# Will this change to a Trainium2 kernel pass its check?

The kernel runs 3 model parts in a row (pe, gru, lumina) on the 8 cores of one Trainium2 chip. It is written with Tile and Bass and kept as a source tree under src/, which a build step joins into one file. The check builds it, runs it in the instruction-level simulator with the race detector on, and compares the outputs with a reference. The source before the change passes.

## The change

~~~diff
--- a/src/common/lanes.py
+++ b/src/common/lanes.py
@@ -1,12 +1,13 @@
 from contextlib import contextmanager
-ENGINES = ("tensor", "vector", "scalar", "gpsimd")
+ENGINES = ("tensor", "vector", "scalar", "gpsimd", "sync")
 class Lanes:
     def __init__(self, kit, name):
         self.kit, self.name = kit, name
-        self.sems = {e: kit.tc.alloc_semaphore(f"{name}_{e}") for e in ENGINES}
+        self.sems = {e: kit.tc.alloc_semaphore(f"{name}_{e}") for e in ENGINES[:4]}
         self.count = dict.fromkeys(ENGINES, 0)
         self.seen = {(a, b): 0 for a in ENGINES for b in ENGINES}
         self.last, self.unmarked = {}, {e: set() for e in ENGINES}
+        self.extra = []
     @contextmanager
     def section(self):
         done = {}
@@ -15,6 +16,8 @@
             for tensor, marks in self.last.items():
                 for engine, n in marks.items():
                     done.setdefault((self.sems[engine], n), []).append(self.kit.arena.placed[tensor][:])
+            for key, tile in self.extra:
+                done.setdefault(key, []).append(tile[:])
             assert not any(self.unmarked.values()), f"unmarked at the end: {self.unmarked}"
     def _waits(self, engine, after):
         need = {}
@@ -52,6 +55,10 @@
     def pool(self, method, *args, after=(), mark=True, **kwargs):
         after = [*after, ("gpsimd", self.count["gpsimd"])]
         return self._emit("gpsimd", method, after, mark, (), args, kwargs)
+    def sp(self, method, *args, after=(), **kwargs):
+        for other, n in self._waits("sync", after):
+            self.kit.nc.sync.wait_ge(self.sems[other], n)
+        return getattr(self.kit.nc.sync, method)(*args, **kwargs)
     def group(self, out, pairs, after=(), **kwargs):
         pairs = list(pairs)
         for i, (lhsT, rhs) in enumerate(pairs):
--- a/src/common/stream.py
+++ b/src/common/stream.py
@@ -16,6 +16,15 @@
         with self.kit.tc.tile_critical(name=f"load{self.n}", done={(sem, 16): [tile[:]] for sem in sems}):
             for sem, (out, src) in zip(sems, pieces):
                 queue.dma_start(out=out, in_=src).then_inc(sem, 16)
+    def load_in(self, L, items, after):
+        n = 0
+        for tile, parts in items:
+            for part in parts:
+                for out, src in _pieces(*part):
+                    sem = self.ring[n]
+                    n += 1
+                    L.sp("dma_start", out=out, in_=src, after=after).then_inc(sem, 16)
+                    L.extra.append(((sem, 16), tile))
 def _pieces(out, src):
     if len(out.shape) < 3:
         return [(out, src)]
--- a/src/lumina/front.py
+++ b/src/lumina/front.py
@@ -3,7 +3,7 @@
 from src.common.warm import warm
 from src.gru import outputs as gru_outputs
 from src.gru.config import SEQ
-from src.lumina import attention, heads
+from src.lumina import attention, heads, load, modulate
 from src.lumina.config import DH, HEADS, KD, KX, OWN, SPLIT, T, TT
 class Front:
     def __init__(self, kit):
@@ -26,10 +26,13 @@
     kit.exchange.gather(lu.nall[:], kit.gru.n[:].rearrange("p k t -> p (k t)"), "R p c -> S p R c", hold=True)
 def run(kit):
     f = Front(kit)
+    gains, late = modulate.gains(f.L), load.late_weights(kit)
     with f.L.section():
         tail = gru_outputs.other_steps(f.L, kit, [f.psum[:, 3], f.psum[:, 4]])
         warm(f.L, f.psum[:, 5], kit.lumina.wqkv[:, 0, 0:512], 6)
+        f.gained = gains()
         heads.shape_input(f)
+        kit.stream.load_in(f.L, late, [f.ready[0]])
         heads.project(f)
         heads.rotate_and_root(f)
         heads.norm_and_turn(f)
--- a/src/lumina/heads.py
+++ b/src/lumina/heads.py
@@ -13,9 +13,9 @@
         out = f.hT[:, i].rearrange("p (i r j) -> p r i j", r=8, j=SEQ)
         g, s = gain[:, i : i + 1], shift[:, i : i + 1]
         if i % 3 == 2:
-            done = L.act("activation", out=out, in_=nall[:, i % KX], func=ACTF.Identity, bias=s, scale=g)
+            done = L.act("activation", out=out, in_=nall[:, i % KX], func=ACTF.Identity, bias=s, scale=g, after=f.gained)
         else:
-            done = L.dve("tensor_scalar", out=out, in0=nall[:, i % KX], scalar1=g, scalar2=s, op0=ALU.mult, op1=ALU.add)
+            done = L.dve("tensor_scalar", out=out, in0=nall[:, i % KX], scalar1=g, scalar2=s, op0=ALU.mult, op1=ALU.add, after=f.gained)
         f.ready.append(done)
 def project(f):
     L, w = f.L, f.kit.lumina.wqkv
--- a/src/lumina/modulate.py
+++ b/src/lumina/modulate.py
@@ -1,33 +1,44 @@
-from src.common.matmul import accumulate
 from src.common.names import ACTF, ALU, BF, F32, P
 from src.lumina.config import KD, MOD_TILES, MODS
-def silu_of_condition(kit):
-    nc, lu, arena = kit.nc, kit.lumina, kit.arena
-    lu.cols.turn(nc, arena.bank("lu_modbank", [P, 1024], BF), kit.const.ident)
-    cond = lu.cols.cols_of("cond")
-    work = arena.tile("lu_silu", [P, 3, KD], F32)
-    a, b, s = (work[:, i, :] for i in range(3))
-    nc.vector.tensor_scalar_min(a, cond, 0.0)
-    nc.vector.tensor_scalar_max(b, cond, 0.0)
-    nc.scalar.activation(out=a, in_=a, func=ACTF.Exp)
-    nc.scalar.activation(out=b, in_=b, func=ACTF.Exp, scale=-1.0)
-    nc.vector.tensor_tensor(out=b, in0=a, in1=b, op=ALU.add)
-    nc.vector.reciprocal(b, b)
-    nc.vector.tensor_tensor(out=s, in0=a, in1=b, op=ALU.mult)
-    lu.silu = arena.tile("lu_silub", [P, KD], BF)
-    nc.vector.tensor_tensor(out=lu.silu[:], in0=s, in1=cond, op=ALU.mult)
-def modulate(kit):
-    nc, lu, arena = kit.nc, kit.lumina, kit.arena
-    bank = arena.bank("lu_modbank", [P, MOD_TILES], F32)
-    for m in range(MOD_TILES):
-        accumulate(kit, bank[:, m : m + 1], ((lu.wmod[:, k, P * m : P * m + P], lu.silu[:, k : k + 1]) for k in range(KD)))
-    own = arena.tile("lu_modown", [P, MOD_TILES], F32)
-    nc.vector.tensor_tensor(out=own[:], in0=bank[:], in1=lu.cols.cols_of("b_mod"), op=ALU.add)
-    lu.mods = arena.tile("lu_mods", [P, 8, MOD_TILES], F32)
-    kit.exchange.gather(lu.mods[:], own[:], "R p m -> S p R m")
-    lu.more = arena.tile("lu_more", [P, 2, KD], F32)
-    for i, m in enumerate((1, 4)):
-        nc.vector.tensor_scalar_add(lu.more[:, i, :], mod(kit, m), 1.0)
+class Modulation:
+    def __init__(self, kit, L):
+        arena = kit.arena
+        self.kit, self.L, self.m = kit, L, 0
+        self.work = arena.tile("lu_silu", [P, 3, KD], F32)
+        self.silu = arena.tile("lu_silub", [P, KD], BF)
+        self.own = arena.tile("lu_modown", [P, MOD_TILES], F32)
+    def silu_of_condition(self, bank, after):
+        L, cols = self.L, self.kit.lumina.cols
+        turned = L.turn(bank[:, : cols.n], cols.rows[:], after=after, mark=True)
+        read = L.dve("tensor_copy", out=cols.cols[:], in_=bank[:, : cols.n], after=[turned])
+        cond = cols.cols_of("cond")
+        a, b, s = (self.work[:, i, :] for i in range(3))
+        low = L.dve("tensor_scalar_min", a, cond, 0.0, after=[read])
+        high = L.dve("tensor_scalar_max", b, cond, 0.0)
+        low = L.act("activation", out=a, in_=a, func=ACTF.Exp, after=[low])
+        high = L.act("activation", out=b, in_=b, func=ACTF.Exp, scale=-1.0, after=[high])
+        mark = L.dve("tensor_tensor", out=b, in0=a, in1=b, op=ALU.add, after=[low, high])
+        mark = L.dve("reciprocal", b, b, after=[mark])
+        mark = L.dve("tensor_tensor", out=s, in0=a, in1=b, op=ALU.mult, after=[mark])
+        self.ready = L.dve("tensor_tensor", out=self.silu[:], in0=s, in1=cond, op=ALU.mult, after=[mark])
+        return read
+    def piece(self, bank, n, after):
+        w = self.kit.lumina.wmod
+        for m in range(self.m, self.m + n):
+            pairs = [(w[:, k, P * m : P * m + P], self.silu[:, k : k + 1]) for k in range(KD)]
+            self.mark = self.L.group(bank[:, m : m + 1], pairs, after=[self.ready, *after])
+        self.m += n
+    def finish(self, bank):
+        assert self.m == MOD_TILES
+        return self.L.dve("tensor_tensor", out=self.own[:], in0=bank, in1=self.kit.lumina.cols.cols_of("b_mod"), op=ALU.add, after=[self.mark])
+    def gather(self):
+        lu = self.kit.lumina
+        lu.mods = self.kit.arena.tile("lu_mods", [P, 8, MOD_TILES], F32)
+        self.kit.exchange.gather(lu.mods[:], self.own[:], "R p m -> S p R m")
+def gains(L):
+    lu = L.kit.lumina
+    lu.more = L.kit.arena.tile("lu_more", [P, 2, KD], F32)
+    return lambda: [L.dve("tensor_scalar_add", lu.more[:, i, :], mod(L.kit, m), 1.0) for i, m in enumerate((1, 4))]
 def mod(kit, m):
     assert 0 <= m < MODS
     return kit.lumina.mods[:].rearrange("p r i -> p (r i)")[:, KD * m : KD * m + KD]
--- a/src/lumina/plan.py
+++ b/src/lumina/plan.py
@@ -2,7 +2,7 @@
 from src.common.lay import lay, lay_banks
 from src.lumina.config import D, DH, FF, HEADS, KD, KF, KX, MOD_TILES, OWN, QKV, T
 BUFS = [
-    *lay(54 * KB, ("lu_wmod", KD * MOD_TILES * 128 * 2, "setup", "lu_mod")),
+    *lay(54 * KB, ("lu_wmod", KD * MOD_TILES * 128 * 2, "setup", "pe_attn")),
     *lay(
         86 * KB,
         ("lu_wqkv", KD * QKV * 2, "gru_drive", "lu_qkv"),
@@ -19,7 +19,7 @@
         ("lu_yT", KD * OWN * 2, "lu_out", "lu_out"),
         ("lu_mix", 8 * 2 * OWN * 2, "lu_qkv", "lu_swap"),
     ),
-    *lay(22 * KB, ("lu_wgu", KD * 2 * FF * 2, "gru_steps", "lu_ffn")),
+    *lay(22 * KB, ("lu_wgu", KD * 2 * FF * 2, "lu_enter", "lu_ffn")),
     *lay(
         196 * KB,
         ("lu_nall", 8 * KX * OWN * 2, "gru_drive", "lu_qkv"),
@@ -63,7 +63,6 @@
     *lay(189 * KB + 512, ("lu_sums", KD * OWN * 4, "lu_out", "lu_out")),
 ]
 BANKS = [
-    *lay_banks(2, ("lu_modbank", 1, "lu_mod", "lu_mod")),
     *lay_banks(0, ("lu_front", 8, "lu_qkv", "lu_attn")),
     *lay_banks(0, ("lu_back", 4, "lu_oproj", "lu_spread")),
     *lay_banks(0, ("lu_mlp", 5, "lu_ffn", "lu_ffn"), ("lu_mlp2", 3, "lu_ffn", "lu_ffn")),
--- a/src/memory.py
+++ b/src/memory.py
@@ -3,7 +3,7 @@
 from src.lumina import plan as lumina_plan
 from src.pe import plan as pe_plan
 STAGES = (
-    "setup pe_norm pe_qkv pe_attn lu_mod pe_swap pe_oproj pe_up pe_down pe_out gru_drive gru_steps gru_out "
+    "setup pe_norm pe_qkv pe_attn pe_swap pe_oproj pe_up pe_down pe_out gru_drive gru_steps gru_out "
     "lu_enter lu_qkv lu_attn lu_swap lu_oproj lu_spread lu_ffn lu_reduce lu_out"
 ).split()
 CONSTANTS = lay(
@@ -22,13 +22,13 @@
     ("pe_low", 2 * 8, "pe_norm", "pe_attn"),
     ("pe_inv", 2 * 16, "pe_norm", "pe_attn"),
     ("pe_bias", 3 * 4, "pe_norm", "pe_attn"),
-    ("lu_rows", 256, "setup", "lu_mod"),
-    ("lu_cols", 21 * 4, "setup", "lu_mod"),
-    ("lu_silu", 3 * 12 * 4, "setup", "lu_mod"),
-    ("lu_silub", 12 * 2, "setup", "lu_mod"),
-    ("lu_modown", 9 * 4, "lu_mod", "pe_swap"),
+    ("lu_rows", 256, "setup", "pe_attn"),
+    ("lu_cols", 21 * 4, "setup", "pe_attn"),
+    ("lu_silu", 3 * 12 * 4, "setup", "pe_attn"),
+    ("lu_silub", 12 * 2, "setup", "pe_attn"),
+    ("lu_modown", 9 * 4, "setup", "pe_swap"),
     ("lu_mods", 72 * 4, "setup", "lu_out"),
-    ("lu_more", 24 * 4, "lu_mod", "lu_out"),
+    ("lu_more", 24 * 4, "lu_enter", "lu_out"),
     ("lu_root", 2 * 24, "lu_qkv", "lu_qkv"),
     ("lu_trig", 2 * 2 * 32 * 2, "setup", "gru_steps"),
     ("lu_gains", 2 * 64 * 2, "setup", "gru_steps"),
--- a/src/pe/ffn.py
+++ b/src/pe/ffn.py
@@ -1,18 +1,31 @@
 from src.common.names import ACTF, ALU, P
 from src.pe.config import FF, KD, KF
+FIRST = 6
 def up(b):
     L, pe = b.L, b.kit.pe
     b.gelu = []
     part = FF // 4
     scaled = L.dve("tensor_tensor", out=pe.bias_down[:], in0=pe.cols.cols_of("b_down"), in1=pe.cols.cols_of("ls_m"), op=ALU.mult)
-    for m in range(KF):
+    slots = [b.banks.take() for _ in range(FIRST)]
+    for k in range(KD):
+        for m, (slot, bank, free) in enumerate(slots):
+            w, at = pe.wup[P * m // part], P * m % part
+            flags = dict(start=k == 0, stop=k == KD - 1, after=[b.h2_ready[k], *free], mark=k == KD - 1)
+            mark = L.pe("matmul", bank, lhsT=w[:, k, at : at + P], rhs=b.h2[:, k, :], **flags)
+            if k == KD - 1:
+                _gelu(b, m, slot, bank, mark)
+    for m in range(FIRST, KF):
         w, at = pe.wup[P * m // part], P * m % part
         slot, bank, free = b.banks.take()
-        mark = L.group(bank, ((w[:, k, at : at + P], b.h2[:, k, :]) for k in range(KD)), after=[*b.h2_ready, *free])
-        b.gelu.append(L.act("activation", out=b.hid[:, m], in_=bank, func=ACTF.Gelu_apprx_tanh, bias=pe.cols.col("b_up", m), after=[mark]))
-        b.banks.give(slot, b.gelu[-1])
-        if m < KD:
-            b.shifted = L.dve("tensor_scalar", out=pe.x1[:, m], in0=pe.x1[:, m], scalar1=pe.bias_down[:, m : m + 1], scalar2=None, op0=ALU.add, after=[scaled])
+        mark = L.group(bank, ((w[:, k, at : at + P], b.h2[:, k, :]) for k in range(KD)), after=free)
+        _gelu(b, m, slot, bank, mark)
+        if m - FIRST < KD:
+            x1 = pe.x1[:, m - FIRST]
+            b.shifted = L.dve("tensor_scalar", out=x1, in0=x1, scalar1=pe.bias_down[:, m - FIRST : m - FIRST + 1], scalar2=None, op0=ALU.add, after=[scaled])
+def _gelu(b, m, slot, bank, mark):
+    bias = b.kit.pe.cols.col("b_up", m)
+    b.gelu.append(b.L.act("activation", out=b.hid[:, m], in_=bank, func=ACTF.Gelu_apprx_tanh, bias=bias, after=[mark]))
+    b.banks.give(slot, b.gelu[-1])
 def down(b):
     L, pe = b.L, b.kit.pe
     part = KF // 8
--- a/src/pe/finish.py
+++ b/src/pe/finish.py
@@ -17,14 +17,13 @@
         self.free = [self.L.dve("tensor_copy", out=out, in_=self.bank[:HALF, :512], after=[mark])]
 def send(kit):
     pe = kit.pe
-    out = kit.outs[0][:, :].rearrange("(t s j) f -> s t j f", s=8, j=SPAN)
-    for t in range(TILES):
-        half, at = divmod(t * SPAN, HALF)
-        kit.nc.sync.dma_start(out=out[0, t], in_=pe.ytok[at : at + SPAN, half])
     pe.sent = ToRank0(kit, "pe", [2, HALF, D], "a p f -> p a f")
     pe.sent.send(pe.ytok[:])
 def store(kit):
     out = kit.outs[0][:, :].rearrange("(t s j) f -> s t j f", s=8, j=SPAN)
+    for t in range(TILES):
+        half, at = divmod(t * SPAN, HALF)
+        kit.nc.gpsimd.dma_start(out=out[0, t], in_=kit.pe.ytok[at : at + SPAN, half])
     def write(queue, parts):
         rows = parts.rearrange("s a (t j) f -> s (a t) j f", j=SPAN)
         for t in range(TILES):
--- a/src/pe/front.py
+++ b/src/pe/front.py
@@ -1,10 +1,12 @@
 from src.common.lanes import Lanes, Ring
 from src.common.names import BF, F32, P
+from src.lumina.modulate import Modulation
 from src.pe import attention, norm, qkv
 from src.pe.config import CHUNKS, D, HEADS, KD, SPAN, T, TILES
 UNITS = attention.UNITS
 EARLY = 1
 AHEAD = ((4, 3, 3, 3, 3), (3, 3, 3, 2, 2), (3, 3, 3, 2, 2), (2, 2, 1, 1, 1), (1, 1, 1, 1, 1), (0,) * 5)
+MOD_UNITS = (1, 2, 3)
 class Front:
     def __init__(self, kit):
         arena, pe = kit.arena, kit.pe
@@ -29,6 +31,8 @@
         self.smax = Ring([self.psum[:, 6], self.psum[:, 7]])
         self.free = {bank: [] for bank in range(8)}
         self.stats, self.evac = {}, {}
+        self.mod = Modulation(kit, self.L)
+        self.modbank = self.psum[:, 4, 300:309]
         self.projected, self.ready = {}, {}
         self.reduced, self.joined, self.row, self.exp, self.mixed, self.divided = {}, {}, {}, {}, {}, {}
     def bf16(self, bank):
@@ -45,11 +49,13 @@
         qkv.fold_norm(f)
         qkv.fill_rows(f)
         qkv.trig_tables(f)
+        f.free[4] = [f.mod.silu_of_condition(f.bf16(4), f.free[4])]
         todo = _maxima(f)
         _project(f, 0, turn=(2, 3, 4, 5), stats=(4, 5))
         _project(f, 1, turn=(6, 7, 8, 9), stats=(6, 7, 8, 9))
         _project(f, 2, todo=todo)
         _attend(f, todo)
+    return f.mod
 def _project(f, c, turn=(), todo=None, stats=()):
     turn = list(turn)
     for t in stats[::2]:
@@ -103,10 +109,14 @@
                 next(todo)
             if pair == 1 and u > 1 and u % HEADS:
                 attention.store(f, u - 2)
+            if u in MOD_UNITS and pair == 0:
+                f.mod.piece(f.modbank, 3, f.free[4])
             if u and pair >= 1:
                 attention.mix(f, u - 1, pair - 1)
         if u:
             attention.divide(f, u - 1)
+        if u == MOD_UNITS[-1]:
+            f.free[4] = [f.mod.finish(f.modbank)]
     for i in range(attention.unit(last)[4]):
         attention.mix(f, last, i)
     attention.divide(f, last)
--- a/src/pe/outproj.py
+++ b/src/pe/outproj.py
@@ -26,17 +26,11 @@
 def second_norm(b):
     L, pe = b.L, b.kit.pe
     centered, root = b.norm.center(2)
+    rstd = b.norm.rstd(1)
     b.h2_ready = []
-    half = KD // 2
-    gained = [L.dve("tensor_scalar_mul", b.c[:, k], b.c[:, k], pe.cols.col("g_m", k), after=[*centered, b.norm.squared]) for k in range(KD)]
-    for i in range(2):
-        here = slice(half * i, half * i + half)
-        mark = L.dve("tensor_tensor", out=b.c[:, here], in0=b.c[:, here], in1=b.norm.rstd(half), op=ALU.mult, after=[root, *gained])
-        for k in range(half * i, half * i + half):
-            bias = pe.cols.col("b_m", k)
-            if k % 4:
-                done = L.act("activation", out=b.h2[:, k], in_=b.c[:, k], func=ACTF.Identity, bias=bias, after=[mark])
-            else:
-                done = L.dve("tensor_scalar_add", b.h2[:, k], b.c[:, k], bias, after=[mark])
-            b.h2_ready.append(done)
+    for k in range(KD):
+        gain, bias = pe.cols.col("g_m", k), pe.cols.col("b_m", k)
+        c = b.c[:, k]
+        mark = L.dve("scalar_tensor_tensor", out=c, in0=c, scalar=gain, in1=rstd[:, 0], op0=ALU.mult, op1=ALU.mult, after=[root, *centered, b.norm.squared])
+        b.h2_ready.append(L.act("activation", out=b.h2[:, k], in_=c, func=ACTF.Identity, bias=bias, after=[mark]))
 
--- a/src/pe/qkv.py
+++ b/src/pe/qkv.py
@@ -25,7 +25,7 @@
 def join_bias(f):
     L, cols = f.L, f.kit.pe.cols
     bank = f.bf16(4)
-    turned = L.turn(bank[:, : cols.n], cols.rows[:], mark=True)
+    turned = L.turn(bank[:, : cols.n], cols.rows[:], after=f.free[4], mark=True)
     mark = L.dve("tensor_copy", out=cols.cols[:], in_=bank[:, : cols.n], after=[turned])
     for i, name in enumerate(("b_q", "b_k", "b_v")):
         done = L.dve("tensor_tensor", out=f.bias[:, i : i + 1], in0=f.psum[:, 5, i : i + 1], in1=cols.col(name), op=ALU.add, after=[mark, *f.free[5]])
--- a/src/schedule.py
+++ b/src/schedule.py
@@ -7,7 +7,6 @@
 from src.lumina import front as lu_front
 from src.lumina import load as lu_load
 from src.lumina import mlp as lu_mlp
-from src.lumina import modulate as lu_modulate
 from src.lumina import rope as lu_rope
 from src.pe import back as pe_back
 from src.pe import finish as pe_finish
@@ -29,15 +28,15 @@
     lu_load.small_loads(kit)
     kit.stream.load(lu_load.mod_weights(kit))
     kit.stream.load(pe_load.early_weights(kit))
-    pe_front.run(kit)
+    mod = pe_front.run(kit)
     kit.stream.load(pe_load.own_rows(kit, pid))
     kit.stream.load(pe_load.late_weights(kit))
     pe_outproj.swap(kit)
     pe_norm.own_residual(kit)
     gru_load.small_loads(kit)
     gru_drive.first_state(kit)
-    lu_modulate.silu_of_condition(kit)
-    lu_modulate.modulate(kit)
+    mod.gather()
+    kit.tc.no_sync_barrier()
     lu_load.trig_loads(kit)
     lu_rope.tables(kit)
     kit.stream.load(pe_load.up_weights(kit, "pe_wup2", 2))
@@ -47,7 +46,6 @@
     kit.stream.load(lu_load.early_weights(kit), depth=4)
     gru_run.run(kit)
     pe_finish.send(kit)
-    kit.stream.load(lu_load.late_weights(kit), depth=4)
 def lumina_layer(kit):
     lu_front.gather(kit)
     kit.tc.no_sync_barrier()
~~~

## Review

The diff moves the modulation into the section of src/pe/front.py, with modbank at self.psum[:, 4, 300:309] and the turn of the condition rows in bank 4. This read asks in which order the calls of run stand.

~~~text
$ cat -n src/pe/front.py | sed -n '1,80p'
1	from src.common.lanes import Lanes, Ring
2	from src.common.names import BF, F32, P
3	from src.pe import attention, norm, qkv
4	from src.pe.config import CHUNKS, D, HEADS, KD, SPAN, T, TILES
5	UNITS = attention.UNITS
6	EARLY = 1
7	AHEAD = ((4, 3, 3, 3, 3), (3, 3, 3, 2, 2), (3, 3, 3, 2, 2), (2, 2, 1, 1, 1), (1, 1, 1, 1, 1), (0,) * 5)
8	class Front:
9	    def __init__(self, kit):
10	        arena, pe = kit.arena, kit.pe
11	        self.kit, self.L = kit, Lanes(kit, "front")
12	        self.psum = arena.bank("pe_front", [P, 8, 512], F32)
13	        self.work = arena.tile("pe_stats", [P, TILES, 16], F32)
14	        nrm = arena.tile("pe_nrm", [P, 4, D], BF)
15	        self.nrm = Ring([nrm[:, i] for i in range(4)])
16	        self.hT = arena.tile("pe_hT", [P, KD, T], BF)
17	        self.raw = arena.tile("pe_raw", [P, 2, T], BF)
18	        turned = arena.tile("pe_turned", [P, 2, 2, 512], BF)
19	        self.turned = Ring([turned[:, i] for i in range(2)])
20	        self.bias = arena.tile("pe_bias", [P, 3], F32)
21	        self.cos, self.sin = arena.tile("pe_cos", [P, T], BF), arena.tile("pe_sin", [P, T], BF)
22	        self.pT = arena.tile("pe_pT", [P, 2, TILES, 512], BF)
23	        self.mixn = arena.tile("pe_mixn", [P, 2, 4, P], BF)
24	        self.small = arena.tile("pe_small", [P, 2, 4, 4], F32)
25	        self.low = arena.tile("pe_low", [P, 2, 4], BF)
26	        self.inverse = arena.tile("pe_inv", [P, 2, 4], F32)
27	        pe.mixT = arena.tile("pe_mixT", [P, 8, TILES, SPAN], BF)
28	        self.turn = Ring([self.bf16(0), self.bf16(1)])
29	        self.smax = Ring([self.psum[:, 6], self.psum[:, 7]])
30	        self.free = {bank: [] for bank in range(8)}
31	        self.stats, self.evac = {}, {}
32	        self.projected, self.ready = {}, {}
33	        self.reduced, self.joined, self.row, self.exp, self.mixed, self.divided = {}, {}, {}, {}, {}, {}
34	    def bf16(self, bank):
35	        return self.psum[:, bank].bitcast(BF)
36	def run(kit):
37	    f = Front(kit)
38	    qkv.head_tiles(f)
39	    with f.L.section():
40	        f.L.act("preload_act_table_set", "natural_log_exp_and_others", mark=False)
41	        norm.rows(f, (0, 1))
42	        norm.turn(f, 0)
43	        norm.turn(f, 1)
44	        norm.rows(f, (2, 3))
45	        qkv.fold_norm(f)
46	        qkv.fill_rows(f)
47	        qkv.trig_tables(f)
48	        todo = _maxima(f)
49	        _project(f, 0, turn=(2, 3, 4, 5), stats=(4, 5))
50	        _project(f, 1, turn=(6, 7, 8, 9), stats=(6, 7, 8, 9))
51	        _project(f, 2, todo=todo)
52	        _attend(f, todo)
53	def _project(f, c, turn=(), todo=None, stats=()):
54	    turn = list(turn)
55	    for t in stats[::2]:
56	        norm.rows(f, (t, t + 1))
57	    def between(n=2):
58	        if turn:
59	            norm.turn(f, turn.pop(0))
60	        for _ in range(n if todo else 0):
61	            next(todo)
62	    at, n = CHUNKS[c]
63	    for i in range(2):
64	        qkv.project(f, i, c)
65	        if (i, c) == (0, 0):
66	            qkv.join_bias(f)
67	        qkv.store_raw(f, i, c)
68	        between()
69	    for i in range(2):
70	        qkv.rotate(f, i, c)
71	        for t in range(n // P // 2):
72	            qkv.values(f, c, n // P // 2 * i + t)
73	            between(1 if n == 512 else 2)
74	    qkv.store_values(f, c)
75	    while turn:
76	        norm.turn(f, turn.pop(0))
77	def _maxima(f):
78	    for u in range(EARLY):
79	        for j in range(2):
80	            for i in range(4):
~~~

The lines show silu_of_condition would stand after trig_tables on line 47 and before join_bias on line 66; writers of bank 4 inside qkv and the later lines are not shown. From the join_bias hunk this read asks which banks fold_norm, join_bias, project and rotate use, and whether each sets or reads f.free[4].

~~~text
$ cat -n src/pe/qkv.py | sed -n '1,80p'
1	from src.common.names import ACTF, ALU, BF, P
2	from src.pe.config import CHUNKS, HEADS, KD, T, TILES
3	def head_tiles(f):
4	    L, pe, arena = f.L, f.kit.pe, f.kit.arena
5	    pe.q = [arena.tile("pe_q", [P, T], BF, h, HEADS) for h in range(HEADS)]
6	    pe.k = [arena.tile("pe_k", [P, T], BF, h, HEADS) for h in range(HEADS)]
7	    pe.v65 = arena.tile("pe_v65", [P, TILES, HEADS, 65], BF)
8	def fill_rows(f):
9	    L, pe = f.L, f.kit.pe
10	    for tile in (*pe.k, *pe.q):
11	        L.pool("memset", tile[64:P, :], 0.0)
12	    for tile in pe.k:
13	        L.pool("memset", tile[64:65, :], 1.0)
14	    f.filled = L.pool("memset", pe.v65[:, :, :, 64:65], 1.0)
15	def fold_norm(f):
16	    L, pe = f.L, f.kit.pe
17	    bank = f.psum[:, 5]
18	    f.weights = []
19	    for i, w in enumerate(pe.wqkv):
20	        mark = L.group(bank[:, i : i + 1], [(w[:, k, :], pe.first[:, 1, k : k + 1]) for k in range(KD)])
21	        gain = pe.first[:, 0, :, None].to_broadcast([P, KD, P])
22	        op = L.pool if i else L.dve
23	        f.weights.append(op("tensor_tensor", out=w[:], in0=w[:], in1=gain, op=ALU.mult, after=[mark]))
24	    f.free[5] = [mark]
25	def join_bias(f):
26	    L, cols = f.L, f.kit.pe.cols
27	    bank = f.bf16(4)
28	    turned = L.turn(bank[:, : cols.n], cols.rows[:], mark=True)
29	    mark = L.dve("tensor_copy", out=cols.cols[:], in_=bank[:, : cols.n], after=[turned])
30	    for i, name in enumerate(("b_q", "b_k", "b_v")):
31	        done = L.dve("tensor_tensor", out=f.bias[:, i : i + 1], in0=f.psum[:, 5, i : i + 1], in1=cols.col(name), op=ALU.add, after=[mark, *f.free[5]])
32	    f.free[4], f.free[5] = [mark], [done]
33	    f.biased = done
34	def wide_trig(kit):
35	    pe = kit.pe
36	    pe.wide = kit.arena.tile("pe_trig128", [P, 2, TILES, HEADS, 32, 2], BF)
37	    for i in range(2):
38	        for h in range(HEADS):
39	            for two in range(2):
40	                kit.nc.gpsimd.tensor_copy(out=pe.wide[:, i, :, h, :, two], in_=pe.trig[:, i])
41	def trig_tables(f):
42	    L, wide = f.L, f.kit.pe.wide
43	    for i, table in enumerate((f.cos, f.sin)):
44	        banks = f.psum[:, (6, 2)[i] : (6, 2)[i] + 2].rearrange("p b n -> p (b n)").bitcast(BF)
45	        for t in range(TILES):
46	            mark = L.turn(banks[:, P * t : P * t + P], wide[:, i, t].rearrange("p h i two -> p (h i two)"), mark=t == TILES - 1)
47	        src = banks[:, :T].rearrange("f (t p) -> f p t", p=P)
48	        f.trig = L.act("copy", out=table[:].rearrange("f (p t) -> f p t", t=TILES), in_=src, after=[mark])
49	        for bank in range(2):
50	            f.free[(6, 2)[i] + bank] = [f.trig]
51	    f.smax.free = [f.free[6], f.free[7]]
52	def project(f, i, c):
53	    at, n = CHUNKS[c]
54	    bank = f.psum[:, 2 + i]
55	    tiles = [f.evac[t] for t in range(at // P, (at + n) // P)]
56	    pairs = [(f.kit.pe.wqkv[i][:, k, :], f.hT[:, k, at : at + n]) for k in range(KD)]
57	    f.projected[i] = f.L.group(bank[:, :n], pairs, after=[*tiles, f.weights[i], *f.free[2 + i]])
58	def store_raw(f, i, c):
59	    at, n = CHUNKS[c]
60	    out, bias = f.raw[:, i, at : at + n], f.bias[:, i : i + 1]
61	    done = f.L.act("activation", out=out, in_=f.psum[:, 2 + i, :n], func=ACTF.Identity, bias=bias, after=[f.projected[i], f.biased])
62	    f.free[2 + i] = [done]
63	def rotate(f, i, c):
64	    L, pe = f.L, f.kit.pe
65	    at, n = CHUNKS[c]
66	    cols = slice(at, at + n)
67	    (raw,) = f.free[2 + i]
68	    slot, work, free = f.turned.take()
69	    straight, crossed = work[:, 0], work[:, 1]
70	    bank = f.psum[:, 4]
71	    mark = L.pe("matmul", bank[:, :n], lhsT=f.kit.const.turn[:], rhs=f.raw[:, i, cols], start=True, stop=True, after=[raw, *f.free[4]], mark=True)
72	    a = L.pool("tensor_tensor", out=straight[:, :n], in0=f.raw[:, i, cols], in1=f.cos[:, cols], op=ALU.mult, after=[raw, f.trig, *free])
73	    b = L.dve("tensor_tensor", out=crossed[:, :n], in0=bank[:, :n], in1=f.sin[:, cols], op=ALU.mult, after=[mark, f.trig, *free])
74	    f.free[4] = [b]
75	    for h, out in enumerate((pe.q, pe.k)[i]):
76	        rows = slice(64 * h, 64 * h + 64)
77	        done = L.dve("tensor_tensor", out=out[0:64, cols], in0=straight[rows, :n], in1=crossed[rows, :n], op=ALU.add, after=[a, b])
78	    f.turned.give(slot, done)
79	    f.ready[i, c] = done
80	def values(f, c, i):
~~~

The earlier lines of this file stopped at line 80, so the loop that the hunk changes was not shown. This read asks where pieces and finish stand among the matmuls of the attention.

~~~text
$ cat -n src/pe/front.py | sed -n '77,120p'
77	def _maxima(f):
78	    for u in range(EARLY):
79	        for j in range(2):
80	            for i in range(4):
81	                yield attention.scores_max(f, u, i, j)
82	    late = None
83	    for u, (c, _) in enumerate(UNITS):
84	        for n, (i, j) in enumerate((i, j) for i in range(CHUNKS[c][1] // P) for j in range(2 if u < EARLY else 0, 3)):
85	            if n == 3 and late is not None:
86	                yield attention.place_max(f, late)
87	                late = None
88	            yield attention.scores_max(f, u, i, j)
89	        attention.join_max(f, u)
90	        late = u
91	    yield attention.place_max(f, late)
92	    while True:
93	        yield None
94	def _attend(f, todo):
95	    f.scores = Ring([f.psum[:, 0:2], f.psum[:, 2:4]], [f.turn.free[0] + f.turn.free[1], f.free[2] + f.free[3]])
96	    last = len(UNITS) - 1
97	    for u in range(last + 1):
98	        while u not in f.row:
99	            next(todo)
100	        for pair in range(TILES // 2):
101	            attention.scores(f, u, pair)
102	            for _ in range(AHEAD[u][pair]):
103	                next(todo)
104	            if pair == 1 and u > 1 and u % HEADS:
105	                attention.store(f, u - 2)
106	            if u and pair >= 1:
107	                attention.mix(f, u - 1, pair - 1)
108	        if u:
109	            attention.divide(f, u - 1)
110	    for i in range(attention.unit(last)[4]):
111	        attention.mix(f, last, i)
112	    attention.divide(f, last)
113	    attention.store(f, last)
~~~

In qkv.py join_bias and rotate write bank 4 and hand f.free[4] on, and pieces would run in units 1 to 3 at pair 0. Banks of place_max, mix, divide and store are not shown. This read, from the calls on lines 86 to 113 of front.py, asks which of them write columns 300 to 308 of bank 4.

~~~text
$ cat -n src/pe/attention.py | sed -n '1,80p'
1	from src.common.names import ACTF, ALU, AX, P
2	from src.pe.config import CHUNKS, HEADS, SCALE, SPAN, TILES
3	UNITS = [(c, h) for c in (1, 2, 0) for h in range(HEADS)]
4	def unit(u):
5	    c, h = UNITS[u]
6	    at, n = CHUNKS[c]
7	    return c, h, at, n, n // P
8	def scores_max(f, u, i, j):
9	    L, pe = f.L, f.kit.pe
10	    c, h, at, n, tiles = unit(u)
11	    key, width = CHUNKS[j]
12	    slot, bank, free = f.smax.take()
13	    q = pe.q[h][:, at + P * i : at + P * i + P]
14	    mark = L.pe("matmul", bank[:, :width], lhsT=q, rhs=pe.k[h][:, key : key + width], start=True, stop=True, after=[f.ready[0, c], f.ready[1, j], f.filled, *free], mark=True)
15	    f.reduced[u] = L.dve("tensor_reduce", out=f.small[:, u % 2, i, j : j + 1], in_=bank[:, :width], axis=AX.X, op=ALU.max, after=[mark])
16	    f.smax.give(slot, f.reduced[u])
17	def join_max(f, u):
18	    tiles = unit(u)[4]
19	    out, parts = f.low[:, u % 2, :tiles], f.small[:, u % 2, :tiles, 0:3]
20	    f.joined[u] = f.L.dve("tensor_reduce", out=out, in_=parts, axis=AX.X, op=ALU.max, negate=True, after=[f.reduced[u]])
21	def place_max(f, u):
22	    L = f.L
23	    c, h, at, n, tiles = unit(u)
24	    row = f.bf16(5)
25	    for i in range(tiles):
26	        turned = L.turn(row[64:65, P * i : P * i + P], f.low[:, u % 2, i : i + 1], after=[f.joined[u], *f.free[5]], mark=i == tiles - 1)
27	    f.row[u] = L.act("copy", out=f.kit.pe.q[h][64:65, at : at + n], in_=row[64:65, :n], after=[turned])
28	    f.free[5] = [f.row[u]]
29	def scores(f, u, pair):
30	    L, pe = f.L, f.kit.pe
31	    c, h, at, n, tiles = unit(u)
32	    slot, bank, free = f.scores.take()
33	    for i in range(2):
34	        key = P * (2 * pair + i)
35	        mark = L.pe("matmul", bank[:, i, :n], lhsT=pe.k[h][:, key : key + P], rhs=pe.q[h][:, at : at + n], start=True, stop=True, after=[f.row[u], *free], mark=i == 1)
36	    out = f.pT[:, u % 2, 2 * pair : 2 * pair + 2, :n]
37	    f.exp[u] = L.act("activation", out=out, in_=bank[:, :, :n], func=ACTF.Exp, scale=SCALE, after=[mark, *f.mixed.get(u - 2, [])])
38	    f.scores.give(slot, f.exp[u])
39	def mix(f, u, i):
40	    c, h, at, n, tiles = unit(u)
41	    done = f.mixed.setdefault(u, [])
42	    if i >= tiles or len(done) > i:
43	        return
44	    pairs = [(f.pT[:, u % 2, t, P * i : P * i + P], f.kit.pe.v65[:, t, h, :]) for t in range(TILES)]
45	    done.append(f.L.group(f.psum[:, 4, 65 * i : 65 * i + 65], pairs, after=[f.exp[u], f.ready[2, 2], *f.free[4]]))
46	def divide(f, u):
47	    L = f.L
48	    c, h, at, n, tiles = unit(u)
49	    bank = f.psum[:, 4, : 65 * tiles].rearrange("p (t e) -> p t e", e=65)
50	    inverse = f.inverse[:, u % 2, :tiles]
51	    mark = L.dve("reciprocal", inverse, bank[:, :, 64], after=f.mixed[u])
52	    shape = [P, tiles, 64]
53	    out = f.mixn[:, c % 2, :tiles, 64 * h : 64 * h + 64]
54	    f.divided[u] = L.dve("tensor_tensor", out=out, in0=bank[:, :, 0:64], in1=inverse[:, :, None].to_broadcast(shape), op=ALU.mult, after=[mark])
55	    f.free[4] = [f.divided[u]]
56	def store(f, u):
57	    L = f.L
58	    c, h, at, n, tiles = unit(u)
59	    first = at // P
60	    bank = f.bf16(5)
61	    for i in range(tiles):
62	        mark = L.turn(bank[:, P * i : P * i + P], f.mixn[:, c % 2, i, :], after=[f.divided[u - 1], f.divided[u], *f.free[5]], mark=i == tiles - 1)
63	    src = bank[:, :n].rearrange("p (t s j) -> p s t j", s=8, j=SPAN)
64	    out = f.kit.pe.mixT[:, :, first : first + tiles, :]
65	    f.free[5] = [L.act("activation", out=out, in_=src, func=ACTF.Identity, bias=f.bias[:, 2:3], after=[mark])]
~~~

The diff also adds a sync engine and an extra list to Lanes. From that hunk this read asks how waits are emitted, how seen and marks are transferred across engines, and what the section does at its end.

~~~text
$ cat -n src/common/lanes.py | sed -n '1,80p'
1	from contextlib import contextmanager
2	ENGINES = ("tensor", "vector", "scalar", "gpsimd")
3	class Lanes:
4	    def __init__(self, kit, name):
5	        self.kit, self.name = kit, name
6	        self.sems = {e: kit.tc.alloc_semaphore(f"{name}_{e}") for e in ENGINES}
7	        self.count = dict.fromkeys(ENGINES, 0)
8	        self.seen = {(a, b): 0 for a in ENGINES for b in ENGINES}
9	        self.last, self.unmarked = {}, {e: set() for e in ENGINES}
10	    @contextmanager
11	    def section(self):
12	        done = {}
13	        with self.kit.tc.tile_critical(name=self.name, done=done):
14	            yield self
15	            for tensor, marks in self.last.items():
16	                for engine, n in marks.items():
17	                    done.setdefault((self.sems[engine], n), []).append(self.kit.arena.placed[tensor][:])
18	            assert not any(self.unmarked.values()), f"unmarked at the end: {self.unmarked}"
19	    def _waits(self, engine, after):
20	        need = {}
21	        for other, n in after:
22	            if n > self.seen[engine, other]:
23	                need[other] = max(n, need.get(other, 0))
24	        for other, n in need.items():
25	            self.seen[engine, other] = n
26	        return list(need.items())
27	    def _emit(self, engine, method, after, mark, operands, args, kwargs):
28	        waits = self._waits(engine, after)
29	        issuer = getattr(self.kit.nc, engine)
30	        attach = 0 if engine == "tensor" else 1
31	        for other, n in waits[attach:]:
32	            issuer.wait_ge(self.sems[other], n)
33	        ins = getattr(issuer, method)(*args, **kwargs)
34	        for other, n in waits[:attach]:
35	            ins.wait_op(self.sems[other], n, "sem-ge")
36	        names = self.unmarked[engine]
37	        names.update(ap.tensor.name for ap in (*args, *kwargs.values(), *operands) if hasattr(ap, "tensor"))
38	        if not mark:
39	            return None
40	        ins.then_inc(self.sems[engine], 1)
41	        self.count[engine] += 1
42	        for name in names:
43	            self.last.setdefault(name, {})[engine] = self.count[engine]
44	        names.clear()
45	        return (engine, self.count[engine])
46	    def pe(self, method, *args, after=(), mark=False, **kwargs):
47	        return self._emit("tensor", method, after, mark, (), args, kwargs)
48	    def dve(self, method, *args, after=(), mark=True, **kwargs):
49	        return self._emit("vector", method, after, mark, (), args, kwargs)
50	    def act(self, method, *args, after=(), mark=True, **kwargs):
51	        return self._emit("scalar", method, after, mark, (), args, kwargs)
52	    def pool(self, method, *args, after=(), mark=True, **kwargs):
53	        after = [*after, ("gpsimd", self.count["gpsimd"])]
54	        return self._emit("gpsimd", method, after, mark, (), args, kwargs)
55	    def group(self, out, pairs, after=(), **kwargs):
56	        pairs = list(pairs)
57	        for i, (lhsT, rhs) in enumerate(pairs):
58	            last = i == len(pairs) - 1
59	            mark = self.pe("matmul", out, lhsT=lhsT, rhs=rhs, start=i == 0, stop=last, after=after if i == 0 else (), mark=last, **kwargs)
60	        return mark
61	    def turn(self, out, in_, after=(), mark=False):
62	        rows, base = in_.shape[0], in_.base_partition()
63	        ident = self.kit.const.ident[base : base + rows, base : base + rows]
64	        return self.pe("transpose", out=out, in_=in_, identity=ident, after=after, mark=mark)
65	class Ring:
66	    def __init__(self, bufs, free=None):
67	        self.bufs = bufs
68	        self.free = free or [[] for _ in bufs]
69	        self.at = -1
70	    def take(self):
71	        self.at = (self.at + 1) % len(self.bufs)
72	        return self.at, self.bufs[self.at], self.free[self.at]
73	    def give(self, at, *marks):
74	        self.free[at] = list(marks)
~~~

Attention writes bank 4 only in columns 0 to 259 at most for four tiles, as 65 times 4 is 260, below modbank's 300; the lanes file shows one semaphore per engine, cumulative counts. From the load_in hunk this read asks how load uses the semaphores of the ring.

~~~text
$ cat -n src/common/stream.py | sed -n '1,40p'
1	from src.common.names import nbytes
2	PIECE = 4096
3	class Stream:
4	    def __init__(self, kit, queue, depth):
5	        self.kit, self.queue, self.n = kit, queue, 0
6	        self.ring = [kit.tc.alloc_semaphore(f"stream{i}") for i in range(depth)]
7	    def load(self, items, queue=None, depth=None):
8	        ring = self.ring[:depth]
9	        for tile, parts in items:
10	            pieces = [piece for part in parts for piece in _pieces(*part)]
11	            for first in range(0, len(pieces), len(ring)):
12	                self._start(tile, pieces[first : first + len(ring)], queue or self.queue, ring)
13	    def _start(self, tile, pieces, queue, ring):
14	        sems = [ring[(self.n + i) % len(ring)] for i in range(len(pieces))]
15	        self.n += len(pieces)
16	        with self.kit.tc.tile_critical(name=f"load{self.n}", done={(sem, 16): [tile[:]] for sem in sems}):
17	            for sem, (out, src) in zip(sems, pieces):
18	                queue.dma_start(out=out, in_=src).then_inc(sem, 16)
19	def _pieces(out, src):
20	    if len(out.shape) < 3:
21	        return [(out, src)]
22	    _, k, n = out.shape
23	    row = n * nbytes(out.dtype)
24	    if k * row <= PIECE:
25	        return [(out, src)]
26	    step = max(1, PIECE // row)
27	    return [(out[:, i : min(i + step, k)], src[:, i : min(i + step, k)]) for i in range(0, k, step)]
28	def whole(tile, src):
29	    return tile, [(tile[:], src)]
~~~

Each load uses ring semaphores with target 16 and hands them to tile_critical; the depth and the clearing were not shown. This search, from the diff's names in schedule, memory and stream, asks for the ring's depth, where ytok and the bank rings are placed or made, and the sizes in config.

~~~text
$ grep -rnE 'Stream\(|late_weights|lu_w[gd]|lu\.w[gdo]|pe_ytok|lay\((18|2[0-9]|3[0-9]|4[0-9]) \* KB|^(KF|KD|FF|D|OWN|T|MOD_TILES|KX|SPAN|TILES|CHUNKS|HALF|HEADS)\b.*=|no_sync_barrier|\.free = |banks = Ring|b\.banks =' src
src/main.py:19:        kit.stream = Stream(kit, nc.sync, depth=16)
src/pe/config.py:2:T, D, DH, FF = 1280, 1024, 64, 4096
src/pe/config.py:4:HEADS = 2
src/pe/config.py:5:TILES, KD, KF = T // 128, D // 128, FF // 128
src/pe/config.py:6:SPAN = 16
src/pe/config.py:7:OWN = TILES * SPAN
src/pe/config.py:8:HALF = OWN // 2
src/pe/config.py:10:CHUNKS = ((0, 256), (256, 512), (768, 512))
src/pe/front.py:30:        self.free = {bank: [] for bank in range(8)}
src/pe/plan.py:6:    *lay(22 * KB, ("pe_wup", KD * FF, "setup", "pe_up")),
src/pe/plan.py:40:        ("pe_ytok", 2 * D * 2, "pe_down", "gru_steps"),
src/pe/finish.py:6:        self.L, self.pe, self.bank, self.n, self.free = L, kit.pe, bank, 0, []
src/pe/finish.py:7:        self.pe.ytok = kit.arena.tile("pe_ytok", [HALF, 2, D], BF)
src/pe/finish.py:17:        self.free = [self.L.dve("tensor_copy", out=out, in_=self.bank[:HALF, :512], after=[mark])]
src/pe/back.py:11:        self.banks = Ring([psum[:, i, :OWN] for i in range(6)])
src/pe/load.py:47:def late_weights(kit):
src/pe/qkv.py:51:    f.smax.free = [f.free[6], f.free[7]]
src/gru/config.py:3:KD = D // 128
src/schedule.py:34:    kit.stream.load(pe_load.late_weights(kit))
src/schedule.py:50:    kit.stream.load(lu_load.late_weights(kit), depth=4)
src/schedule.py:53:    kit.tc.no_sync_barrier()
src/schedule.py:59:    kit.tc.no_sync_barrier()
src/common/lanes.py:68:        self.free = free or [[] for _ in bufs]
src/lumina/config.py:2:T, D, DH = 256, 1536, 64
src/lumina/config.py:4:KD = D // 128
src/lumina/config.py:5:HEADS = 3
src/lumina/config.py:7:KX = KD // HALVES
src/lumina/config.py:9:FF = 512
src/lumina/config.py:10:KF = FF // 128
src/lumina/config.py:11:OWN = T // 8
src/lumina/config.py:13:MOD_TILES = MODS * KD // 8
src/lumina/mlp.py:17:        banks = Ring([psum[:, i] for i in range(4)])
src/lumina/mlp.py:19:            warm(L, psum[:, 4], lu.wdown[:, 0, 0:512], 8)
src/lumina/mlp.py:34:                pairs = ((lu.wgu[:, k, i, P * m : P * m + P], h2[:, k]) for k in range(KD))
src/lumina/mlp.py:49:                mark = L.pe("matmul", bank[:, :T], lhsT=lu.wdown[:, k, cols], rhs=self.hid[:, k], start=k == 0, stop=k == KF - 1, after=after, mark=k == KF - 1)
src/lumina/plan.py:11:    *lay(6 * KB, ("lu_wdown", KF * D * 2, "gru_drive", "lu_out")),
src/lumina/plan.py:22:    *lay(22 * KB, ("lu_wgu", KD * 2 * FF * 2, "gru_steps", "lu_ffn")),
src/lumina/finish.py:17:        warm(L, psum[:, 4], lu.wdown[:, 0, 0:512], 8)
src/lumina/back.py:25:        warm(L, psum[:, 3], lu.wo[0][:, 0, 0:512], 4)
src/lumina/back.py:45:        mark = L.group(out[:, m], ((lu.wo[j // 8][:, j % 8, cols], mixr[:, j]) for j in range(16)))
(47 lines in all)
~~~

The ring has 16 semaphores, the six back banks are separate, and pe_ytok is placed only from pe_down to gru_steps on plan line 40. The pieces of late_weights were not shown. This read, from the store hunk, asks where pe_finish.store stands in the schedule, and where barriers fall.

~~~text
$ cat -n src/schedule.py | sed -n '1,76p'
1	from src.gru import drive as gru_drive
2	from src.gru import load as gru_load
3	from src.gru import outputs as gru_outputs
4	from src.gru import run as gru_run
5	from src.lumina import back as lu_back
6	from src.lumina import finish as lu_finish
7	from src.lumina import front as lu_front
8	from src.lumina import load as lu_load
9	from src.lumina import mlp as lu_mlp
10	from src.lumina import modulate as lu_modulate
11	from src.lumina import rope as lu_rope
12	from src.pe import back as pe_back
13	from src.pe import finish as pe_finish
14	from src.pe import front as pe_front
15	from src.pe import load as pe_load
16	from src.pe import norm as pe_norm
17	from src.pe import outproj as pe_outproj
18	from src.pe import qkv as pe_qkv
19	def run(kit):
20	    pe_layer(kit)
21	    gru_layer(kit)
22	    lumina_layer(kit)
23	def pe_layer(kit):
24	    nc, pe = kit.nc, kit.pe
25	    pid = nc.sync.partition_id()
26	    pe_load.first_loads(kit)
27	    kit.stream.load(pe_load.first_weights(kit))
28	    pe_qkv.wide_trig(kit)
29	    lu_load.small_loads(kit)
30	    kit.stream.load(lu_load.mod_weights(kit))
31	    kit.stream.load(pe_load.early_weights(kit))
32	    pe_front.run(kit)
33	    kit.stream.load(pe_load.own_rows(kit, pid))
34	    kit.stream.load(pe_load.late_weights(kit))
35	    pe_outproj.swap(kit)
36	    pe_norm.own_residual(kit)
37	    gru_load.small_loads(kit)
38	    gru_drive.first_state(kit)
39	    lu_modulate.silu_of_condition(kit)
40	    lu_modulate.modulate(kit)
41	    lu_load.trig_loads(kit)
42	    lu_rope.tables(kit)
43	    kit.stream.load(pe_load.up_weights(kit, "pe_wup2", 2))
44	    pe_back.run(kit)
45	def gru_layer(kit):
46	    kit.stream.load(gru_load.weights(kit))
47	    kit.stream.load(lu_load.early_weights(kit), depth=4)
48	    gru_run.run(kit)
49	    pe_finish.send(kit)
50	    kit.stream.load(lu_load.late_weights(kit), depth=4)
51	def lumina_layer(kit):
52	    lu_front.gather(kit)
53	    kit.tc.no_sync_barrier()
54	    pe_finish.store(kit)
55	    lu_front.run(kit)
56	    lu_back.swap(kit)
57	    lu_back.run(kit)
58	    lu_back.gather(kit)
59	    kit.tc.no_sync_barrier()
60	    gru_outputs.send_and_store(kit)
61	    mlp = lu_mlp.Mlp(kit)
62	    mlp.first_half()
63	    mlp.scatter(0)
64	    mlp.second_half()
65	    mlp.scatter(1)
66	    lu_finish.run(kit)
67	    lu_finish.send_and_store(kit)
~~~

The schedule shows store on line 54 after lu_front.gather and a barrier, so the moved reads of pe_ytok come after lumina has entered, while its plan ends it at gru_steps. This read asks for the placement and stage ends in src/memory.py.

~~~text
$ cat -n src/memory.py | sed -n '1,80p'
1	from src.common.lay import lay
2	from src.gru import plan as gru_plan
3	from src.lumina import plan as lumina_plan
4	from src.pe import plan as pe_plan
5	STAGES = (
6	    "setup pe_norm pe_qkv pe_attn lu_mod pe_swap pe_oproj pe_up pe_down pe_out gru_drive gru_steps gru_out "
7	    "lu_enter lu_qkv lu_attn lu_swap lu_oproj lu_spread lu_ffn lu_reduce lu_out"
8	).split()
9	CONSTANTS = lay(
10	    0,
11	    ("ident", 256, "setup", "lu_out"),
12	    ("ones", 256, "setup", "lu_out"),
13	    ("turn", 256, "setup", "lu_out"),
14	    ("eps", 8, "setup", "lu_out"),
15	    ("pe_cols", 84 * 4, "pe_norm", "pe_down"),
16	    ("pe_rows", 256, "setup", "pe_norm"),
17	    ("pe_first", 2 * 8 * 2, "setup", "pe_norm"),
18	    ("pe_trig", 2 * 10 * 32 * 2, "setup", "setup"),
19	    ("pe_stats", 10 * 64, "setup", "pe_norm"),
20	    ("pe_bias_o", 8 * 4, "pe_oproj", "pe_up"),
21	    ("pe_bias_down", 8 * 4, "pe_oproj", "pe_up"),
22	    ("pe_low", 2 * 8, "pe_norm", "pe_attn"),
23	    ("pe_inv", 2 * 16, "pe_norm", "pe_attn"),
24	    ("pe_bias", 3 * 4, "pe_norm", "pe_attn"),
25	    ("lu_rows", 256, "setup", "lu_mod"),
26	    ("lu_cols", 21 * 4, "setup", "lu_mod"),
27	    ("lu_silu", 3 * 12 * 4, "setup", "lu_mod"),
28	    ("lu_silub", 12 * 2, "setup", "lu_mod"),
29	    ("lu_modown", 9 * 4, "lu_mod", "pe_swap"),
30	    ("lu_mods", 72 * 4, "setup", "lu_out"),
31	    ("lu_more", 24 * 4, "lu_mod", "lu_out"),
32	    ("lu_root", 2 * 24, "lu_qkv", "lu_qkv"),
33	    ("lu_trig", 2 * 2 * 32 * 2, "setup", "gru_steps"),
34	    ("lu_gains", 2 * 64 * 2, "setup", "gru_steps"),
35	)
36	BUFS = [*CONSTANTS, *pe_plan.BUFS, *gru_plan.BUFS, *lumina_plan.BUFS]
37	BANKS = [*pe_plan.BANKS, *gru_plan.BANKS, *lumina_plan.BANKS]
~~~

The arena itself is not shown here; pe_ytok's end at gru_steps remains the question of weight. From the memory hunk and plan names this search asks for the offsets and stage spans of the tiles placed by lay, so that neighbours of pe_ytok, lu_wgu and lu_wmod can be computed.

~~~text
$ grep -rnE 'KB|"|lay' src/pe/plan.py
1:from src.common.arena import KB
2:from src.common.lay import lay, lay_banks
5:    *lay(6 * KB, ("pe_wo", KD * D * 2, "setup", "pe_oproj")),
6:    *lay(22 * KB, ("pe_wup", KD * FF, "setup", "pe_up")),
7:    *lay(54 * KB, ("pe_wup2", KD * FF, "pe_swap", "pe_up")),
8:    *lay(
9:        86 * KB,
10:        ("pe_x", TILES * D * 2, "setup", "pe_norm"),
11:        ("pe_nrm", 4 * D * 2, "setup", "pe_norm"),
12:        ("pe_wqkv", KD * 384 * 2, "setup", "pe_qkv"),
13:        ("pe_hT", KD * T * 2, "pe_norm", "pe_qkv"),
14:        ("pe_trig128", 2 * T * 2, "setup", "pe_norm"),
16:    *lay(86 * KB, ("pe_wdown", KF * D * 2, "pe_attn", "pe_down")),
17:    *lay(
18:        150 * KB,
19:        ("pe_raw", 2 * T * 2, "pe_norm", "pe_qkv"),
20:        ("pe_q", 2 * T * 2, "pe_norm", "pe_attn"),
21:        ("pe_k", 2 * T * 2, "pe_norm", "pe_attn"),
22:        ("pe_v65", TILES * 2 * 65 * 2, "pe_norm", "pe_attn"),
23:        ("pe_cos", T * 2, "setup", "pe_qkv"),
24:        ("pe_sin", T * 2, "setup", "pe_qkv"),
25:        ("pe_pT", 2 * TILES * 512 * 2, "pe_norm", "pe_attn"),
26:        ("pe_mixn", 2 * 1024, "pe_norm", "pe_attn"),
27:        ("pe_mixT", T * 2, "pe_norm", "pe_swap"),
28:        ("pe_xT", KD * OWN * 2, "pe_swap", "pe_oproj"),
29:        ("pe_small", 2 * 64, "pe_norm", "pe_attn"),
31:    *lay(202 * KB, ("pe_turned", 4 * 1024, "pe_norm", "pe_qkv")),
32:    *lay(202 * KB, ("pe_xown", 2 * D * 2, "pe_attn", "pe_swap")),
33:    *lay(150 * KB, ("pe_mixr", KD * OWN * 2, "pe_attn", "pe_oproj")),
34:    *lay(
35:        170 * KB,
36:        ("pe_x1", KD * OWN * 4, "pe_oproj", "pe_down"),
37:        ("pe_work", KF * OWN * 2, "pe_oproj", "pe_down"),
38:        ("pe_h2", KD * OWN * 2, "pe_oproj", "pe_up"),
39:        ("pe_stat2", 2 * OWN * 4, "pe_oproj", "pe_up"),
40:        ("pe_ytok", 2 * D * 2, "pe_down", "gru_steps"),
41:        ("pe_yT", KD * OWN * 2, "pe_oproj", "lu_qkv"),
45:    *lay_banks(0, ("pe_turn", 2, "pe_swap", "pe_swap")),
46:    *lay_banks(0, ("pe_front", 8, "pe_norm", "pe_attn")),
47:    *lay_banks(0, ("pe_back", 7, "pe_oproj", "pe_down")),
~~~

From the hunk on lu_wgu and lu_wmod this read asks which lumina tiles lie over the bytes of pe_ytok and over those of lu_wgu, and from which stage on each one is alive.

~~~text
$ cat -n src/lumina/plan.py | sed -n '1,75p'
1	from src.common.arena import KB
2	from src.common.lay import lay, lay_banks
3	from src.lumina.config import D, DH, FF, HEADS, KD, KF, KX, MOD_TILES, OWN, QKV, T
4	BUFS = [
5	    *lay(54 * KB, ("lu_wmod", KD * MOD_TILES * 128 * 2, "setup", "lu_mod")),
6	    *lay(
7	        86 * KB,
8	        ("lu_wqkv", KD * QKV * 2, "gru_drive", "lu_qkv"),
9	        ("lu_wo", 16 * D * 2, "gru_drive", "lu_oproj"),
10	    ),
11	    *lay(6 * KB, ("lu_wdown", KF * D * 2, "gru_drive", "lu_out")),
12	    *lay(
13	        18 * KB,
14	        ("lu_c0", KX * OWN * 4, "gru_out", "gru_out"),
15	        ("lu_sq0", KX * OWN * 2, "gru_out", "gru_out"),
16	        ("lu_stat0", 2 * OWN * 4, "gru_out", "gru_out"),
17	        ("lu_n0", KX * OWN * 2, "gru_out", "lu_enter"),
18	        ("lu_small", HEADS * 2 * 2 * 4, "lu_qkv", "lu_attn"),
19	        ("lu_yT", KD * OWN * 2, "lu_out", "lu_out"),
20	        ("lu_mix", 8 * 2 * OWN * 2, "lu_qkv", "lu_swap"),
21	    ),
22	    *lay(22 * KB, ("lu_wgu", KD * 2 * FF * 2, "gru_steps", "lu_ffn")),
23	    *lay(
24	        196 * KB,
25	        ("lu_nall", 8 * KX * OWN * 2, "gru_drive", "lu_qkv"),
26	        ("lu_mixr", 8 * 2 * OWN * 2, "gru_drive", "lu_oproj"),
27	        ("lu_h2all", 8 * KD * OWN * 2, "gru_drive", "lu_ffn"),
28	    ),
29	    *lay(
30	        168 * KB,
31	        ("lu_straight", 2 * 2 * 64 * 4, "pe_swap", "lu_qkv"),
32	        ("lu_crossed", 2 * 2 * 64 * 4, "pe_swap", "lu_qkv"),
33	    ),
34	    *lay(170 * KB, ("lu_parts", 8 * KD * OWN * 2, "gru_drive", "lu_out")),
35	    *lay(
36	        49 * KB,
37	        ("lu_hT", KD * T * 2, "lu_enter", "lu_qkv"),
38	        ("lu_square", 2 * 384 * 4, "lu_qkv", "lu_qkv"),
39	        ("lu_unit", 2 * 384 * 4, "lu_qkv", "lu_qkv"),
40	        ("lu_crossed2", 2 * 384 * 4, "lu_qkv", "lu_qkv"),
41	        ("lu_qk", 2 * 384 * 2, "lu_qkv", "lu_qkv"),
42	        ("lu_v", 2 * HEADS * DH * 2, "lu_qkv", "lu_attn"),
43	        ("lu_qkT", 2 * HEADS * T * 2, "lu_qkv", "lu_attn"),
44	        ("lu_p", 3 * 2 * T * 2, "lu_qkv", "lu_attn"),
45	        ("lu_pT", 3 * 2 * T * 2, "lu_qkv", "lu_attn"),
46	    ),
47	    *lay(
48	        176 * KB,
49	        ("lu_hid", KF * T * 2, "lu_ffn", "lu_ffn"),
50	        ("lu_gate", 2 * T * 4, "lu_ffn", "lu_ffn"),
51	        ("lu_part", 8 * KD * OWN * 2, "lu_ffn", "lu_reduce"),
52	        ("lu_ytok", D * 2, "lu_out", "lu_out"),
53	    ),
54	    *lay(
55	        189 * KB + 512,
56	        ("lu_c", KD * OWN * 4, "lu_oproj", "lu_spread"),
57	        ("lu_sq", KD * OWN * 2, "lu_oproj", "lu_spread"),
58	        ("lu_stat", 2 * OWN * 4, "lu_oproj", "lu_spread"),
59	        ("lu_x2", KD * OWN * 4, "lu_oproj", "lu_out"),
60	        ("lu_x2b", KD * OWN * 2, "lu_oproj", "lu_spread"),
61	        ("lu_h2", KD * OWN * 2, "lu_oproj", "lu_spread"),
62	    ),
63	    *lay(189 * KB + 512, ("lu_sums", KD * OWN * 4, "lu_out", "lu_out")),
64	]
65	BANKS = [
66	    *lay_banks(2, ("lu_modbank", 1, "lu_mod", "lu_mod")),
67	    *lay_banks(0, ("lu_front", 8, "lu_qkv", "lu_attn")),
68	    *lay_banks(0, ("lu_back", 4, "lu_oproj", "lu_spread")),
69	    *lay_banks(0, ("lu_mlp", 5, "lu_ffn", "lu_ffn"), ("lu_mlp2", 3, "lu_ffn", "lu_ffn")),
70	    *lay_banks(0, ("lu_end", 5, "lu_out", "lu_out")),
71	]
~~~

The plans put pe_ytok at 170 KB plus 5120, 10240, 2560 and 1280 bytes, so bytes 193280 to 197375. Among lumina tiles, lu_c at byte 194048 overlaps it, from lu_oproj, after store. lu_wgu takes 22 to 46 KB. This read, from line 36 of memory.py, asks which GRU tiles lie over either range up to gru_out.

~~~text
$ cat -n src/gru/plan.py | sed -n '1,60p'
1	from src.common.arena import KB
2	from src.common.lay import lay, lay_banks
3	from src.gru.config import D, GATES, KD, LAST, ROWS, SEQ, STEPS
4	BUFS = [
5	    *lay(
6	        22 * KB,
7	        ("gru_win", KD * 3 * D * 2, "pe_down", "gru_drive"),
8	        ("gru_wback", KD * 3 * D * 2, "pe_down", "gru_steps"),
9	        ("gru_wo", KD * D * 2, "pe_down", "lu_qkv"),
10	    ),
11	    *lay(
12	        153 * KB,
13	        ("gru_rows", 256, "pe_swap", "pe_oproj"),
14	        ("gru_cols", 24 * 4, "pe_swap", "lu_qkv"),
15	        ("gru_h0rows", D * 2, "pe_swap", "pe_oproj"),
16	        ("gru_h0", KD * SEQ * 2, "pe_swap", "gru_steps"),
17	        ("gru_drive", STEPS * 2 * KD * SEQ * 2, "gru_drive", "gru_steps"),
18	        ("gru_drive_n", STEPS * KD * SEQ * 4, "gru_drive", "gru_steps"),
19	        ("gru_states", 2 * KD * SEQ * 4, "gru_drive", "gru_steps"),
20	        ("gru_work", 3 * KD * SEQ * 4, "gru_steps", "gru_steps"),
21	        ("gru_shifted", KD * LAST * 4, "gru_drive", "gru_out"),
22	        ("gru_trail", KD * ROWS * 2, "gru_steps", "lu_qkv"),
23	        ("gru_yT", KD * ROWS * 2, "gru_out", "lu_oproj"),
24	        ("gru_ytok", D * 2, "gru_out", "lu_attn"),
25	    ),
26	]
27	assert GATES * 128 == 3 * D
28	BANKS = [
29	    *lay_banks(3, ("gru_turn", 2, "pe_swap", "pe_swap")),
30	    *lay_banks(0, ("gru_psum", 8, "gru_drive", "gru_out")),
31	]
~~~

The last read placed GRU tiles from 22 KB and 153 KB; gru_yT and gru_ytok would need to stay below lu_parts at 170 KB, so none likely reaches pe_ytok at 193280. The clearing of ring semaphores inside tile_critical was not read and stays open.

## Verdict

1. The change moves the Lumina modulation into the PE front section, loads lu_wgu inside the Lumina section, moves the local output DMA into store, and interleaves the up matmuls.
2. Bank 4: silu_of_condition returns its copy mark, which the changed join_bias awaits; rotate (qkv.py 71) waits f.free[4]. Pieces use columns 300 to 308; mix (attention.py 45) ends at column 259. Pieces in units 2 and 3 wait divide through line 55, and finish follows divide(2). Closed.
3. The last rotate writes bank 4 before _attend, and the first piece waits its mark. Closed.
4. pe_ytok: store (schedule.py 54) reads it after its planned end, gru_steps. Its bytes, 193280 to 197375, meet lu_c at 194048 only from lu_oproj, after store; lu_nall starts at 200704. GRU tiles from 153 KB likely end below 170 KB.
5. lu_wgu, 22 to 46 KB from lu_enter, lies below lu_hT at 49 KB; gru_win has ended at gru_drive. Likely closed.
6. up takes six separate banks (back.py 11), so interleaved accumulation groups do not share one; later groups follow the waits for all h2 parts on the same engine. Closed.
7. load_in reuses ring semaphores with target 16 and registers them at the section end. Their clearing was not read: this is the heaviest open risk, likely handled by tile_critical. The exchange, second_norm helpers and late_weights pieces were not read either.

Forecast: passes.

## The check

~~~text
tile_stack_pe_gru_lumina.py: 45 modules, 1797 lines
Relative error of output 0 in the simulator: 2.964e-03
Relative error of output 1 in the simulator: 3.948e-03
Relative error of output 2 in the simulator: 4.400e-03
1 passed
~~~

## What the pass rests on

The check passed, with relative errors up to 4.400e-03. The wait weighed now is the added after=f.free[4] in join_bias, qkv.py. This search asks which engine sets f.evac, since project(0, 0) waits evac marks before join_bias and could order the tensor engine after the vector copy by another way.

~~~text
$ grep -rnE 'evac|f\.weights|f\.free\[4\]' src/pe
src/pe/norm.py:38:    f.evac[t] = L.act("copy", out=out, in_=src, after=[last])
src/pe/norm.py:39:    f.turn.give(at, f.evac[t])
src/pe/front.py:33:        self.stats, self.evac = {}, {}
src/pe/front.py:52:        f.free[4] = [f.mod.silu_of_condition(f.bf16(4), f.free[4])]
src/pe/front.py:113:                f.mod.piece(f.modbank, 3, f.free[4])
src/pe/front.py:119:            f.free[4] = [f.mod.finish(f.modbank)]
src/pe/attention.py:45:    done.append(f.L.group(f.psum[:, 4, 65 * i : 65 * i + 65], pairs, after=[f.exp[u], f.ready[2, 2], *f.free[4]]))
src/pe/attention.py:55:    f.free[4] = [f.divided[u]]
src/pe/qkv.py:18:    f.weights = []
src/pe/qkv.py:23:        f.weights.append(op("tensor_tensor", out=w[:], in0=w[:], in1=gain, op=ALU.mult, after=[mark]))
src/pe/qkv.py:28:    turned = L.turn(bank[:, : cols.n], cols.rows[:], after=f.free[4], mark=True)
src/pe/qkv.py:32:    f.free[4], f.free[5] = [mark], [done]
src/pe/qkv.py:55:    tiles = [f.evac[t] for t in range(at // P, (at + n) // P)]
src/pe/qkv.py:57:    f.projected[i] = f.L.group(bank[:, :n], pairs, after=[*tiles, f.weights[i], *f.free[2 + i]])
src/pe/qkv.py:71:    mark = L.pe("matmul", bank[:, :n], lhsT=f.kit.const.turn[:], rhs=f.raw[:, i, cols], start=True, stop=True, after=[raw, *f.free[4]], mark=True)
src/pe/qkv.py:74:    f.free[4] = [b]
src/pe/qkv.py:84:    f.values = L.group(f.psum[:, 5, P * i : P * i + P], pairs, after=[f.evac[t], f.weights[2], *f.free[5]])
~~~

The search shows evac on the scalar engine, norm.py line 38, and project(0, 0) on the tensor engine waiting evac, weights[0] from fold_norm and free[2] from trig_tables, all issued before the condition copy or not depending on it. Does the wait in join_bias alone order the second turn into bank 4?

The after=f.free[4] on the turn in join_bias makes the tensor engine wait until the vector engine has copied the Lumina columns out of bank 4, as silu_of_condition returns that copy's mark. The turn of the PE rows writes the same columns of bank 4. The waits of project(0, 0), which stands between, are on marks that do not follow the copy. Without the argument the write and the vector read are unordered, and the race detector should report a data race on pe_front.

~~~diff
--- a/src/pe/qkv.py
+++ b/src/pe/qkv.py
@@ -25,7 +25,7 @@
 def join_bias(f):
     L, cols = f.L, f.kit.pe.cols
     bank = f.bf16(4)
-    turned = L.turn(bank[:, : cols.n], cols.rows[:], after=f.free[4], mark=True)
+    turned = L.turn(bank[:, : cols.n], cols.rows[:], mark=True)
     mark = L.dve("tensor_copy", out=cols.cols[:], in_=bank[:, : cols.n], after=[turned])
     for i, name in enumerate(("b_q", "b_k", "b_v")):
         done = L.dve("tensor_tensor", out=f.bias[:, i : i + 1], in0=f.psum[:, 5, i : i + 1], in1=cols.col(name), op=ALU.add, after=[mark, *f.free[5]])
~~~

Data race: the race detector should report the tensor engine's transpose from join_bias against the vector engine's tensor_copy of silu_of_condition, both on bank 4 of pe_front.

~~~text
tile_stack_pe_gru_lumina.py: 45 modules, 1797 lines
E   concourse.bass_interp.WorkerRaceCondition: Worker process crashed during simulation: 1 (exit code 1), 2 (exit code 1), 3 (exit code 1), 4 (exit code 1), 5 (exit code 1), 6 (exit code 1), 7 (exit code 1), 8 (exit code 1)
E   Worker 1 raised bass_rust.PsumBankConflict: PSUM bank conflict (core 0): PE WRITE(pe_front_0_271) and the earlier DVE READ(pe_front_0_271) both use PSUM bank 4, partitions 0-31, and nothing orders them: the earlier instruction is DVE instruction #23 and engine PE is only synchronized with DVE instructions through #22. Two engines may not access one 2048-byte PSUM bank within the same 32-partition quadrant at the same time, reads included and whether or not their bytes overlap (here partitions 0-127 on DVE and 0-127 on PE): the bank is one single-ported RAM per partition and the hardware does not arbitrate. On trn2 the NEFF runs to completion and NRT reports TRAINIUM_NC_ERROR_TYPE_PSUM_COLLISION (NRT_EXEC_COMPLETED_WITH_ERR, code 1004), a colliding read can return corrupted data and a colliding Activation or DVE write is mostly dropped; measured for every pairing of a PE write, an Activation read or write and a DVE read or write in one block, clean across quadrants and across banks. Order the two with a semaphore wait, or put them on different banks. (neuron-cc's scheduler fences 
E   Prior Instruction I-395 : DVE TensorCopy wait:S[front_tensor]>=8 out=[dt.float32@lu_cols_208_set:[[21, 128], [1, 21]]] in=[dt.bfloat16@pe_front_0_271_set+4096:[[8192, 128], [1, 21]]]  update:S[front_vector]++1 layer=timed_kernel
E   Current Instruction I-424 :  PE Matmult wait:S[DMASW0_88]>=32 out=[dt.bfloat16@pe_front_0_271_set+4096:[[8192, 128], [1, 83]]] in=[dt.bfloat16@ident_100_set:[[128, 83], [1, 83]], dt.bfloat16@pe_rows_121_set:[[128, 83], [1, 128]]] start_tensor_calc=True stop_tensor_calc=True is_transpose=True tile_size=(128, 128) tile_position=(0, 0)  update:S[front_tensor]++1 layer=timed_kernel
E   Prior READ AP: PhysicalAccessPattern(ap=[[8192, 128], [1, 21]], offset=4096, dtype=dt.bfloat16, dynamic_ap_info=None, memref='pe_front_0_271', memsetref='pe_front_0_271_set', shape_register=None, bass_ap=None)
E   Current WRITE AP: PhysicalAccessPattern(ap=[[8192, 128], [1, 83]], offset=4096, dtype=dt.bfloat16, dynamic_ap_info=None, memref='pe_front_0_271', memsetref='pe_front_0_271_set', shape_register=None, bass_ap=None)
E   Prior Instruction Traceback:
E     File "test_sim_stack_pe_gru_lumina.py", line 1161, in test_tile_stack_pe_gru_lumina
E       _rtest()
E     File "test_sim_stack_pe_gru_lumina.py", line 867, in test_tile_stack_pe_gru_lumina
E       _ret = tile_stack_pe_gru_lumina_kernel(tc, ins, outs)
E     File "src/main.py:20, in tile_stack_pe_gru_lumina_kernel
E       schedule__run(kit)
E     File "src/schedule.py:19, in schedule__run
E       schedule__pe_layer(kit)
E     File "src/schedule.py:31, in schedule__pe_layer
E       mod = pe_front__run(kit)
E     File "src/pe/front.py:52, in pe_front__run
E       f.free[4] = [f.mod.silu_of_condition(f.bf16(4), f.free[4])]
E     File "src/lumina/modulate.py:13, in silu_of_condition
E       read = L.dve("tensor_copy", out=cols.cols[:], in_=bank[:, : cols.n], after=[turned])
E     File "src/common/lanes.py:52, in dve
E       return self._emit("vector", method, after, mark, (), args, kwargs)
E     File "src/common/lanes.py:36, in _emit
E       ins = getattr(issuer, method)(*args, **kwargs)
E   Current Instruction Traceback:
E     File "test_sim_stack_pe_gru_lumina.py", line 1161, in test_tile_stack_pe_gru_lumina
E       _rtest()
E     File "test_sim_stack_pe_gru_lumina.py", line 867, in test_tile_stack_pe_gru_lumina
E       _ret = tile_stack_pe_gru_lumina_kernel(tc, ins, outs)
E     File "src/main.py:20, in tile_stack_pe_gru_lumina_kernel
E       schedule__run(kit)
E     File "src/schedule.py:19, in schedule__run
E       schedule__pe_layer(kit)
E     File "src/schedule.py:31, in schedule__pe_layer
E       mod = pe_front__run(kit)
E     File "src/pe/front.py:54, in pe_front__run
E       pe_front___project(f, 0, turn=(2, 3, 4, 5), stats=(4, 5))
E     File "src/pe/front.py:72, in pe_front___project
E       pe_qkv__join_bias(f)
...
E       return self._emit("tensor", method, after, mark, (), args, kwargs)
E     File "src/common/lanes.py:36, in _emit
E       ins = getattr(issuer, method)(*args, **kwargs)
E   (The other workers' errors are in this exception's `raised`, and on stderr.)
1 failed
~~~

## Why

silu_of_condition returns the mark of its vector tensor_copy out of bank 4 of pe_front, and the changed join_bias in src/pe/qkv.py makes the tensor engine wait for it before its turn writes that bank. With that wait the check passed; with only it removed, worker 1 raised PsumBankConflict between that DVE read, instruction #23, and that PE write, with PE synchronized only through DVE #22. The runs do not isolate the waits of the modulation pieces, the ring semaphores of load_in or the later read of pe_ytok.

In these runs, the turn of join_bias into bank 4 held with no earlier condition copy out of that bank, or with that copy awaited, and failed with the copy unordered.

Read before the verdict: src/pe/front.py:1-80, src/pe/qkv.py:1-80, src/pe/front.py:77-120, src/pe/attention.py:1-80, src/common/lanes.py:1-80, src/common/stream.py:1-40, src/schedule.py:1-76, src/memory.py:1-80, src/lumina/plan.py:1-75, src/gru/plan.py:1-60.
